# Will this change to a Trainium2 kernel pass its check?

The kernel runs 3 model parts in a row (switch, bloom560, glmedge) on the 8 cores of one Trainium2 chip. It is written with Tile and Bass and kept as a source tree under src/, which a build step joins into one file. The check builds it, runs it in the instruction-level simulator with the race detector on, and compares the outputs with a reference. The source before the change passes.

## The change

~~~diff
--- a/src/bloom560/prepare.py
+++ b/src/bloom560/prepare.py
@@ -2,7 +2,6 @@
 from src.common import columns
 from src.common.arena import BF
 from src.common.kernel import ACTF, ALU
-from src.common.warm import warm
 def zero(k):
     a, g = k.a, k.nc.gpsimd
     for tile in (a.gx2, a.bx2):
@@ -43,11 +42,10 @@
 def biases(k):
     nc, a, v, pe, dve = k.nc, k.a, k.nc.vector, k.pe, k.dve
     pe.wait(v, pe(columns.turn(k, a.bank(7))))
-    warm(k, 3, 4)
     cols = dve(v.tensor_copy(a.cols[:], a.bank(7).bitcast(BF)[:, 0 : columns.NT]))
     dve.wait(nc.tensor, cols)
+    pad(k)
     for m in range(3):
-        warm(k, 3, 2)
         out = a.bank(7)[:, m : m + 1]
         for t in range(KIN):
             nc.tensor.matmul(out, a.wraw2[:, m, t, :], a.ba2[:, t : t + 1], start=t == 0, stop=False)
--- a/src/bloom560/sections.py
+++ b/src/bloom560/sections.py
@@ -13,25 +13,24 @@
         k, "bloom_norm",
         pe="ps comb back_in ident z2 zeros",
         act="ps zeros y0b mv2 z2t",
-        dve="ps y0b st2 mv2 z2 qa2 qb2 v2",
+        dve="ps y0b st2 mv2 z2",
     ):
         touch(k, pe="comb", act="z2t", dve="y0b z2")
         k.act.wait(k.nc.scalar, k.act(k.nc.scalar.activation(k.a.y0b[:, 767:768], k.a.zeros[:, 0:1], ACTF.Copy)))
         front.norm(k, *combine.combine(k))
         finished(k, k.dve, "z2t")
-        prepare.pad(k)
 def attend(k):
     with section(
         k, "bloom_attention",
         pe="ps ident vrows wraw2 ba2 wext2 bx2 wqkv2 zall2_0 zall2_1 vt2 qa2 qb2 k2 p2 pt2 v2 nat2 zeros",
         act="ps zeros bias2 qa2 vt2 v2 s2 negm2 p2 pt2 mix2",
-        dve="ps cols bias2 qb2 k2 alibi2 negm2 s2 pt2 rec2 nat2 mix2",
+        dve="ps cols bias2 qa2 qb2 k2 v2 alibi2 negm2 s2 pt2 rec2 nat2 mix2",
         pool="strip3",
     ):
         glm_front.constants(k)
         touch(k, pe="wqkv2", act="qa2 vt2 v2 p2", dve="k2 qb2 s2 mix2")
         biases = prepare.biases(k)
-        warm(k, 3, 9)
+        warm(k, 3, 10)
         rest(k, "z2t")
         load.load_up(k, (6,))
         k.dve.wait(k.nc.sync, biases)
@@ -52,7 +51,7 @@
         rest(k, "mix2")
         late = load.load_down(k, range(4, 8))
         outproj.begin(k)
-        warm(k, 2, 7)
+        warm(k, 2, 4)
         ticks = outproj.project(k)
         k.pe.wait(nc.sync, ticks[-1])
         loaded = glm_load.load_gate_up(k) | {"g": gain}
--- a/src/common/softmax.py
+++ b/src/common/softmax.py
@@ -1,5 +1,6 @@
 from src.common.arena import BF
 from src.common.kernel import ACTF, ALU
+from src.common.warm import warm
 COLUMNS = (slice(0, 65), slice(65, 130))
 def spread(half, i, n, turned):
     if n == 4:
@@ -128,11 +129,14 @@
         self.mix(n - 3)
         self.turn(n - 1, slice(1, 2))
         self.copy(n - 1)
+        warm(self.k, 1, 1)
         self.send(n - 8, 4)
         self.mix(n - 2)
         self.normalize(n - 4, 3)
         self.mix(n - 1)
+        warm(self.k, 1, 2)
         self.send(n - 4, 3, on_act=True)
         self.normalize(n - 1, 1)
         self.send(n - 1, 1)
+        warm(self.k, 1, 5)
 
--- a/src/glmedge/sections.py
+++ b/src/glmedge/sections.py
@@ -1,5 +1,4 @@
 from src.common.order import finished, section
-from src.common.stream import rest
 from src.common.warm import touch, warm
 from src.glmedge import mlp
 def feed(k):
@@ -12,7 +11,7 @@
         k.nc.scalar.preload_act_table_set("silu_and_others")
         touched = touch(k, pe="w3g own3 y1b", act="x4 gate3 part3_0", spare=4)
         mlp.residual(k)
-        warm(k, 3, 11)
+        warm(k, 3, 5)
         turned = mlp.turn(k)
         k.pe.wait(k.nc.sync, k.pe.n)
         warm(k, 3, 3)
@@ -24,6 +23,5 @@
         mlp.add_up(k, 0)
         finished(k, k.act, "y2_0")
         finished(k, k.dve, "y2_0")
-        mlp.add_up(k, 1)
-        rest(k, "part3_1")
+        k.pe.wait(k.nc.sync, mlp.add_up(k, 1))
 
--- a/src/schedule.py
+++ b/src/schedule.py
@@ -27,9 +27,9 @@
         exchange(k, [(a.x4n[:], a.z4[1:32:2, :])], repeat="R j f -> S (R j) f")
         y1.send()
         glm.feed(k)
-        on_rank0(k, lambda: y0.store(range(4)))
+        on_rank0(k, lambda: (y0.store(range(4)), y1.own(), y1.store(range(2))))
         exchange(k, [(a.parts3_0[:], a.part3_0[:]), (a.parts3_1[:], a.part3_1[:])], rearrange="R (S j) f -> S (R j) f", sizes=dict(j=16))
         glm.finish(k)
-        on_rank0(k, lambda: (y1.own(), y1.store(range(4))))
+        on_rank0(k, lambda: y1.store(range(2, 4)))
         blocks_to_rank0(k, [(a.y2_0, a.y2all_0, slice(0, 1024)), (a.y2_1, a.y2all_1, slice(1024, 2048))], k.outs[2])
 
--- a/src/switch/sections.py
+++ b/src/switch/sections.py
@@ -89,7 +89,6 @@
         k.pool.wait(nc.scalar, zeros)
         k.pool.wait(nc.tensor, late)
         attention.Attention(k, x, ones, {0: [*keys, (k.dve, own)], 1: [(k.act, first_v)]}).run()
-        warm(k, 0, 4)
 def dispatch(k):
     a = k.a
     with section(
~~~

## Review

The change moves prepare.pad from the norm section into biases, retires or adds warm calls, replaces rest on part3_1 with a wait, and reorders y1 stores. What does src/bloom560/prepare.py read and write in pad, zero and biases, and which engines do it?

~~~text
$ cat -n src/bloom560/prepare.py | sed -n '1,80p'
1	from src.bloom560.config import BIG, KIN
2	from src.common import columns
3	from src.common.arena import BF
4	from src.common.kernel import ACTF, ALU
5	from src.common.warm import warm
6	def zero(k):
7	    a, g = k.a, k.nc.gpsimd
8	    for tile in (a.gx2, a.bx2):
9	        g.memset(tile[:], 0.0)
10	    return k.pool(g.memset(a.wext2[:, :, 4:6, :], 0.0))
11	def pad(k):
12	    a, v = k.a, k.nc.vector
13	    v.memset(a.qa2[64:128, :], 0.0)
14	    v.memset(a.qb2[0:64, :], 0.0)
15	    k.dve(v.memset(a.v2[:, :, :, 64:65], 1.0))
16	def alongside(k):
17	    a, g, v, s, pool, dve, act = k.a, k.nc.gpsimd, k.nc.vector, k.nc.scalar, k.pool, k.dve, k.act
18	    ints = a.alibi2[:, 1, :].bitcast(a.counti.dtype)
19	    pool.wait(v, pool(g.iota(ints, pattern=[[1, 1024]], base=-896, channel_multiplier=-1)))
20	    dve.wait(v, dve(v.tensor_scalar_mul(a.alibi2[:, 0, :], ints, a.slope2[:, 0:1])))
21	    yield
22	    scaled = dve(v.tensor_scalar_mul(a.alibi2[:, 1, :], ints, a.slope2[:, 1:2]))
23	    yield
24	    dve.wait(g, scaled)
25	    for h in range(2):
26	        out = a.alibi2[:, h, :]
27	        last = g.affine_select(out=out, in_=out, pattern=[[-1, 1024]], compare_op=ALU.is_ge, fill=-BIG, base=896, channel_multiplier=1)
28	    pool(last)
29	    for f, b in ((a.ga2f, a.ga2), (a.gx2f, a.gx2), (a.gm2f, a.gm2)):
30	        v.tensor_copy(f[:], b[:])
31	    cast = dve(v.tensor_copy(a.bm2f[:], a.bm2[:]))
32	    dve.wait(s, cast)
33	    dve.wait(v, cast)
34	    scaled = None
35	    for t in range(KIN + 1):
36	        if scaled is not None:
37	            act.wait(v, scaled)
38	            out = a.wqkv2[0:43, t - 1, :, :]
39	            dve(v.scalar_tensor_tensor(out, a.wext2[0:43, :, t - 1, :], a.gx2f[0:43, t - 1 : t], out, op0=ALU.mult, op1=ALU.add))
40	        if t < KIN:
41	            scaled = act(s.activation(a.wqkv2[:, t, :, :], a.wraw2[:, :, t, :], ACTF.Copy, scale=a.ga2f[:, t : t + 1]))
42	        yield
43	def biases(k):
44	    nc, a, v, pe, dve = k.nc, k.a, k.nc.vector, k.pe, k.dve
45	    pe.wait(v, pe(columns.turn(k, a.bank(7))))
46	    warm(k, 3, 4)
47	    cols = dve(v.tensor_copy(a.cols[:], a.bank(7).bitcast(BF)[:, 0 : columns.NT]))
48	    dve.wait(nc.tensor, cols)
49	    for m in range(3):
50	        warm(k, 3, 2)
51	        out = a.bank(7)[:, m : m + 1]
52	        for t in range(KIN):
53	            nc.tensor.matmul(out, a.wraw2[:, m, t, :], a.ba2[:, t : t + 1], start=t == 0, stop=False)
54	        for t in range(KIN):
55	            last = nc.tensor.matmul(out, a.wext2[0:43, m, t, :], a.bx2[0:43, t : t + 1], start=False, stop=t == KIN - 1)
56	    pe.wait(v, pe(last))
57	    dve.wait(v, cols)
58	    at = columns.AT["bloom560_b_q"]
59	    dve.wait(v, dve(v.tensor_tensor(a.bias2[:, 0:3], a.bank(7)[:, 0:3], a.cols[:, at : at + 3], op=ALU.add)))
60	    return dve(v.tensor_scalar(a.bias2[:, 3:4], a.bias2[:, 0:1], 0.125, None, op0=ALU.mult))
~~~

In src/bloom560/prepare.py pad (lines 11-15) writes qa2, qb2 and v2 on VectorE with no wait; biases (43-60) never waits on it. What does src/bloom560/sections.py order between those writes and the rest of attention?

~~~text
$ cat -n src/bloom560/sections.py | sed -n '1,80p'
1	from src.bloom560 import attention, front, load, mlp, outproj, prepare
2	from src.common.kernel import ACTF
3	from src.common.norm import LN_EXP
4	from src.common.order import finished, section
5	from src.common.stream import rest
6	from src.common.warm import touch, warm
7	from src.glmedge import front as glm_front
8	from src.glmedge import load as glm_load
9	from src.glmedge import mlp as glm_mlp
10	from src.switch import combine
11	def begin(k):
12	    with section(
13	        k, "bloom_norm",
14	        pe="ps comb back_in ident z2 zeros",
15	        act="ps zeros y0b mv2 z2t",
16	        dve="ps y0b st2 mv2 z2 qa2 qb2 v2",
17	    ):
18	        touch(k, pe="comb", act="z2t", dve="y0b z2")
19	        k.act.wait(k.nc.scalar, k.act(k.nc.scalar.activation(k.a.y0b[:, 767:768], k.a.zeros[:, 0:1], ACTF.Copy)))
20	        front.norm(k, *combine.combine(k))
21	        finished(k, k.dve, "z2t")
22	        prepare.pad(k)
23	def attend(k):
24	    with section(
25	        k, "bloom_attention",
26	        pe="ps ident vrows wraw2 ba2 wext2 bx2 wqkv2 zall2_0 zall2_1 vt2 qa2 qb2 k2 p2 pt2 v2 nat2 zeros",
27	        act="ps zeros bias2 qa2 vt2 v2 s2 negm2 p2 pt2 mix2",
28	        dve="ps cols bias2 qb2 k2 alibi2 negm2 s2 pt2 rec2 nat2 mix2",
29	        pool="strip3",
30	    ):
31	        glm_front.constants(k)
32	        touch(k, pe="wqkv2", act="qa2 vt2 v2 p2", dve="k2 qb2 s2 mix2")
33	        biases = prepare.biases(k)
34	        warm(k, 3, 9)
35	        rest(k, "z2t")
36	        load.load_up(k, (6,))
37	        k.dve.wait(k.nc.sync, biases)
38	        load.load_up(k, (2, 7))
39	        load.load_row_biases(k)
40	        load.load_down(k, range(4))
41	        attention.attention(k, biases)
42	def feed(k):
43	    nc = k.nc
44	    with section(
45	        k, "bloom_mlp",
46	        pe="ps zeros ones brow2 ident y0b got2 wo2 z3 h3t hid2 y1b " + " ".join(f"wd2_{i}" for i in range(8)),
47	        act="ps zeros mv2 shift2 z3 h3t gm2f bm2f hid2 cols r3 gate3",
48	        dve="g3 g3f w3u",
49	    ):
50	        gain = glm_load.load_gain(k)
51	        touch(k, pe="wo2 wu2_0 wu2_3 wu2_6 wu2_2 wu2_7 wd2_0 wd2_1", act="hid2", dve="z3 h3t")
52	        rest(k, "mix2")
53	        late = load.load_down(k, range(4, 8))
54	        outproj.begin(k)
55	        warm(k, 2, 7)
56	        ticks = outproj.project(k)
57	        k.pe.wait(nc.sync, ticks[-1])
58	        loaded = glm_load.load_gate_up(k) | {"g": gain}
59	        ready = outproj.norm(k, ticks)
60	        glm_front.own_rows(k)
61	        finished(k, k.dve, "own3")
62	        gelu = mlp.up(k, ready)
63	        finished(k, k.pe, *(f"wu2_{i}" for i in range(8)))
64	        k.pe.wait(nc.sync, k.pe.n)
65	        glm_load.load_down(k)
66	        nc.scalar.preload_act_table_set(LN_EXP)
67	        glm_mlp.fold(k, loaded, "gate", range(8))
68	        done = mlp.down(k, gelu, late)
69	        warm(k, 3, 10)
70	        glm_front.scale(k, glm_front.round_rows(k, done))
71	        finished(k, k.dve, *"ps st2 mv2 shift2 z3 h3t gm2f bm2f junk3 r3 strip3 w3g z4".split())
72	        glm_mlp.fold(k, loaded, "up", range(8))
~~~

In src/bloom560/sections.py touch (line 32) precedes biases and hence the moved pad; act lists qa2 and v2, dve qb2. What does touch in src/common/warm.py do to those tiles, and what does warm write and where?

~~~text
$ cat -n src/common/warm.py | sed -n '1,70p'
1	from src.common.kernel import ACTF
2	def warm(k, bank, n):
3	    out = k.a.bank(bank) if isinstance(bank, int) else bank
4	    for _ in range(n):
5	        k.nc.tensor.matmul(out, k.a.zeros[:, 0:128], k.a.zeros[:], start=True, stop=True)
6	def touch(k, pe="", act="", dve="", bank=7, spare=6):
7	    nc, column = k.nc, k.a.first_column
8	    for name in pe.split():
9	        nc.tensor.matmul(k.a.bank(bank)[0:1, 0:1], column(name), k.a.zeros[:, 0:1], start=True, stop=True)
10	    for names, eng, c, row in ((act, nc.scalar, k.act, 0), (dve, nc.vector, k.dve, 32)):
11	        cells = [column(name) for name in names.split()] + [k.a.bank(spare)[row : row + 1, 0:1]]
12	        for cell in cells:
13	            rows = slice(0, 128) if cell.shape[0] == 128 else slice(row, row + 1)
14	            last = eng.activation(cell, k.a.zeros[rows, 0:1], ACTF.Copy) if eng is nc.scalar else eng.memset(cell, 0.0)
15	        c.wait(eng, c(last))
16	    return k.dve.n
~~~

The same lines of src/bloom560/sections.py leave open what section and finished mean to Tile's ordering. How does src/common/order.py treat the listed tiles per engine, and what does it refuse?

~~~text
$ cat -n src/common/order.py | sed -n '1,80p'
1	from contextlib import contextmanager
2	class Counter:
3	    def __init__(self, tc, name, engine):
4	        self.sem, self.engine, self.n = tc.alloc_semaphore(name), engine, 0
5	        self.seen = {}
6	    def __call__(self, ins, by=1):
7	        ins.then_inc(self.sem, by)
8	        self.n += by
9	        return self.n
10	    def wait(self, engine, tick):
11	        if tick > self.seen.get(engine, 0):
12	            engine.wait_ge(self.sem, tick)
13	            self.seen[engine] = tick
14	    def reset(self):
15	        self.n, self.seen = 0, {}
16	def finished(k, counter, *names):
17	    k.early.setdefault((counter.sem, counter.n), []).extend(getattr(k.a, x)[:] for x in names)
18	@contextmanager
19	def section(k, name, **uses):
20	    counters = dict(pe=k.pe, act=k.act, dve=k.dve, pool=k.pool)
21	    for c in counters.values():
22	        c.reset()
23	    k.stream.reset()
24	    k.early, done = {}, {}
25	    with k.tc.tile_critical(name=name, done=done):
26	        yield
27	        for which, names in uses.items():
28	            c = counters[which]
29	            assert c.n, (name, which)
30	            done.setdefault((c.sem, c.n), []).extend(getattr(k.a, x)[:] for x in names.split())
31	        for key, tensors in (*k.early.items(), *k.stream.done.items()):
32	            done.setdefault(key, []).extend(tensors)
~~~

The change adds three warm calls in src/common/softmax.py on bank 1. Which banks does the softmax pipeline use, and on which engine orders do the new warm matmuls depend?

~~~text
$ cat -n src/common/softmax.py | sed -n '1,80p'
1	from src.common.arena import BF
2	from src.common.kernel import ACTF, ALU
3	COLUMNS = (slice(0, 65), slice(65, 130))
4	def spread(half, i, n, turned):
5	    if n == 4:
6	        return [(half.rearrange("p s (b j) -> p b s j", b=2), turned.rearrange("p (b s j) -> p b s j", b=2, s=8))]
7	    pairs, at = [], 0
8	    while n:
9	        m, b, s = 2 - i % 2 if n > 1 else 1, i // 2, 4 * (i % 2)
10	        pairs.append((half[:, s : s + 4 * m, 32 * b : 32 * b + 32], turned[:, at : at + 128 * m].rearrange("p (s j) -> p s j", j=32)))
11	        i, n, at = i + m, n - m, at + 128 * m
12	    return pairs
13	class Units:
14	    key = v = s = p = pt = nat = negm = rec = back = None
15	    units = on_dve = ()
16	    def __init__(self, k):
17	        self.k, self.t, self.last = k, {}, len(self.units) - 1
18	    def wait(self, engine, *key):
19	        counter, tick = self.t[key]
20	        counter.wait(engine, tick)
21	    def mixed(self, u):
22	        return (6 + u // 4 % 2 if u < self.last else 7 - u // 4 % 2), self.units[u][1] % 4
23	    def halves(self, u):
24	        n = self.units[u][2] // 128
25	        mid = (n + 1) // 2 if u == self.last else n
26	        return [(i, lo, hi, bank) for i, lo, hi, bank in ((0, 0, mid, 4 + u % 2), (1, mid, n, 0)) if lo < hi]
27	    def score(self, u):
28	        k, nc, (head, tile, n) = self.k, self.k.nc, self.units[u]
29	        if u >= 2:
30	            self.wait(nc.tensor, "max", u - 2)
31	        out = k.a.bank(2 * (u % 2), 2)
32	        for x in range(0, n, 512):
33	            last = nc.tensor.matmul(out[:, x : min(n, x + 512)], self.q(head, tile), self.key[:, x : min(n, x + 512)], start=True, stop=True)
34	        self.t["score", u] = k.pe, k.pe(last)
35	    def maximum(self, u):
36	        k, v, (head, tile, n) = self.k, self.k.nc.vector, self.units[u]
37	        self.wait(v, "score", u)
38	        if u >= 2:
39	            self.wait(v, "exp", u - 2, 0)
40	        self.t["max", u] = k.dve, k.dve(v.tensor_tensor_reduce(
41	            out=self.s[:, u % 2, 0:n], in0=k.a.bank(2 * (u % 2), 2)[:, 0:n], in1=self.bias(head, tile, n), scale=-1.0, scalar=3.0e38,
42	            op0=ALU.add, op1=ALU.min, accum_out=self.negm[:, u : u + 1],
43	        ))
44	    def exp(self, u):
45	        k, s = self.k, self.k.nc.scalar
46	        self.wait(s, "max", u)
47	        if u >= 2:
48	            self.wait(s, "turn", u - 2, 0)
49	        for i, lo, hi, _ in self.halves(u):
50	            x = slice(128 * lo, 128 * hi)
51	            self.t["exp", u, i] = k.act, k.act(s.activation(self.p[:, u % 2, x], self.s[:, u % 2, x], ACTF.Exp, bias=self.negm[:, u : u + 1], scale=-1.0))
52	    def turn(self, u, only=slice(None)):
53	        k, nc = self.k, self.k.nc
54	        for i, lo, hi, bank in self.halves(u)[only]:
55	            self.wait(nc.tensor, "exp", u, i)
56	            if u >= 2:
57	                self.wait(nc.tensor, *(("max", u - 1) if i else ("copy", u - 2, 0)))
58	            for j in range(lo, hi):
59	                last = nc.tensor.transpose(k.a.bank(bank, dtype=BF)[:, 128 * (j - lo) : 128 * (j - lo) + 128], self.weights(self.p[:, u % 2, :], j), k.a.ident[:])
60	            self.t["turn", u, i] = k.pe, k.pe(last)
61	    def copy(self, u):
62	        k, nc = self.k, self.k.nc
63	        on_dve = u in self.on_dve or u == self.last
64	        eng, c, copy = (nc.vector, k.dve, nc.vector.tensor_copy) if on_dve else (nc.scalar, k.act, nc.scalar.copy)
65	        for i, lo, hi, bank in self.halves(u):
66	            self.wait(eng, "turn", u, i)
67	            if u >= 2 and not i:
68	                self.wait(eng, "mix", u - 2)
69	            self.t["copy", u, i] = c, c(copy(self.pt[:, u % 2, 128 * lo : 128 * hi], k.a.bank(bank, dtype=BF)[:, 0 : 128 * (hi - lo)]))
70	    def mix(self, u):
71	        k, nc, (bank, place), taken = self.k, self.k.nc, self.mixed(u), COLUMNS[self.units[u][0]]
72	        if u % 4 == 0 and u >= 8:
73	            self.wait(nc.tensor, "sent", u - 8)
74	        if u == self.last:
75	            self.wait(nc.tensor, "sent", u - 7)
76	        out, v, n = k.a.bank(bank)[:, 128 * place : 128 * place + 65], self.v[:].rearrange("p j h e -> p j (h e)"), self.units[u][2] // 128
77	        for i, lo, hi, _ in self.halves(u):
78	            self.wait(nc.tensor, "copy", u, i)
79	            for j in range(lo, hi):
80	                last = nc.tensor.matmul(out, self.pt[:, u % 2, 128 * j : 128 * j + 128], v[:, j, taken], start=j == 0, stop=j == n - 1)
~~~

pad on VectorE shares qa2 and v2 with touch on ScalarE; touch writes first_column(name). What shape does first_column have in src/common/arena.py?

~~~text
$ cat -n src/common/arena.py | sed -n '1,40p'
1	from concourse import mybir
2	BF, F32, I32 = mybir.dt.bfloat16, mybir.dt.float32, mybir.dt.int32
3	SIZE = {BF: 2, F32: 4, I32: 4}
4	BYTES = 210_944
5	W0 = 0
6	WD2, WU2, WO2, WQ2 = 0, 65_536, 131_072, 147_456
7	A0 = 158_208
8	C0 = 206_848
9	def nbytes(free, dtype):
10	    n = SIZE[dtype]
11	    for x in free:
12	        n *= x
13	    return n
14	class Arena:
15	    def __init__(self, tc, *plans):
16	        nc = tc.nc
17	        nc.alloc_sbuf_tensor("arena", [128, BYTES], mybir.dt.uint8)
18	        base = nc.sbuf_base - BYTES
19	        self.plan = {}
20	        for plan in plans:
21	            for name, (offset, free, dtype) in plan.items():
22	                assert name not in self.plan and offset % 32 == 0 and offset + nbytes(free, dtype) <= BYTES, name
23	                self.plan[name] = (offset, free, dtype)
24	                setattr(self, name, nc.alloc_sbuf_tensor_at(name, [128, *free], dtype, offset=base + offset))
25	        self.ps = nc.alloc_psum_tensor("ps", [128, 4096], F32)
26	    def first_column(self, name):
27	        column = getattr(self, name)[:]
28	        while len(column.shape) > 2:
29	            column = column[:, 0]
30	        return column[:, 0:1]
31	    def bank(self, b, n=1, dtype=F32):
32	        view = self.ps[:, 512 * b : 512 * (b + n)]
33	        return view if dtype == F32 else view.bitcast(dtype)
34	def stack(base, *items, end=BYTES):
35	    plan, at = {}, base
36	    for name, free, dtype in items:
37	        plan[name] = (at, free, dtype)
38	        at += -(-nbytes(free, dtype) // 32) * 32
39	    assert at <= end, (items[-1][0], at, end)
40	    return plan
~~~

Which lines of docs name tile_critical or block_collective?

~~~text
$ grep -rnE 'tile_critical|block_collective' docs
(library or docs, not printed)
~~~

first_column (arena.py 26-30) keeps 128 partitions, so the ScalarE touch writes qa2[0:128, 0:1], overlapping pad's VectorE memset of qa2[64:128, :]. Does columns.turn, run before pad, make PE wait on ScalarE?

~~~text
$ cat -n src/common/columns.py | sed -n '1,16p'
1	from src.common.arena import BF
2	TURNED = (("bloom560_b_up", 32), ("bloom560_b_q", 1), ("bloom560_b_k", 1), ("bloom560_b_v", 1))
3	AT, NT = {}, 0
4	for _name, _n in TURNED:
5	    AT[_name] = NT
6	    NT += _n
7	def direct(k, tile, name, n, first=0, rows=128):
8	    vec = k.ins[name][:]
9	    return k.stream.load(tile, tile[0:rows, 0:n], vec[first : first + rows * n].rearrange("(p c) -> p c", c=n))
10	def load_turned(k):
11	    rows = k.a.vrows
12	    return [k.stream.load(rows, rows[AT[name] : AT[name] + n, :], k.ins[name][:].rearrange("(c p) -> c p", p=128)) for name, n in TURNED]
13	def turn(k, out):
14	    return k.nc.tensor.transpose(out.bitcast(BF)[:, 0:NT], k.a.vrows[0:NT, :], k.a.ident[0:NT, 0:NT])
15	def turned(a, name, i=0):
16	    return a.cols[:, AT[name] + i : AT[name] + i + 1]
~~~

The grep in docs pointed to programming-models/02-tile.md lines 118, 128 and 140 on critical sections. What does the page say of waits and of done?

~~~text
$ cat -n docs/trainium-docs/programming-models/02-tile.md | sed -n '114,185p'
(library or docs, not printed)
~~~

columns.turn holds no ScalarE wait; docs 02-tile.md says Tile puts no waits between a body's own instructions. A ScalarE write of zero and a VectorE write of zero to qa2[64:128, 0] may count as a race despite equal values. The open question is the detector: which lib lines define its conflict rule for two writes?

~~~text
$ grep -rnE '(class|def) .*[Rr]ace|write.after.write|WriteWrite|both.*writes? the same' lib/concourse
(library or docs, not printed)
~~~

The grep in lib pointed to lib/concourse/race_detector.pyi lines 41 and 112; none of the waits shown puts VectorE or PE behind the ScalarE touch before pad. What conflict rule does the detector state, by clocks or by values?

~~~text
$ cat -n lib/concourse/race_detector.pyi | sed -n '36,115p'
(library or docs, not printed)
~~~

race_detector.pyi names per-engine clocks (line 74) and shows no rule that excuses equal values; its general conflict rule was not shown. The unordered qa2 writes weigh most. Does the check on the changed kernel report a data race there?

## Verdict

1. The change moves prepare.pad from bloom_norm into biases, after cols. Its VectorE memset writes qa2[64:128, :] (prepare.py 13).
2. Section attend touches qa2 on ScalarE first (sections.py 32). first_column keeps 128 partitions (arena.py 26-30), so warm.py 13-14 write qa2[0:128, 0:1]; the overlap is qa2[64:128, 0:1].
3. Before, pad lay in an earlier section that listed qa2 under dve, and under done= later code that depends on a body's use of a listed tile waits for the listed value (02-tile.md). Now both writes lie in one body, and Tile puts no waits between a body's own instructions.
4. ScalarE waits on its own touch (warm.py 15). Ahead of pad, VectorE waits on its touch and on columns.turn (prepare.py 45), a PE transpose with no wait on the ScalarE touch (columns.py 14). Nothing printed orders the two writes. Both write zero, so values agree, but a clock-based detector likely reports it.
5. qb2 is touched by VectorE; the v2 touch reaches element 0 and pad column 64, so these do not overlap.
6. Tail warms use bank 1. Its maximum of unit n-2 is awaited by PE (softmax.py 57). Warms after the last PE tick against next-section bank users stay partly open.
7. The part3_1 rest becomes a SyncE wait on PE. The earlier y1.store follows y1.send (schedule.py 28). SyncE blocking there and semaphore reuse stay open, weighed low.

Forecast: data race.

## The check

~~~text
tile_stack_switch_bloom560_glmedge.py: 40 modules, 1707 lines
E   concourse.bass_interp.WorkerRaceCondition: Worker process crashed during simulation: 1 (exit code 1), 2 (exit code 1), 3 (exit code 1), 4 (exit code 1), 5 (exit code 1), 6 (exit code 1), 7 (exit code 1), 8 (exit code 1)
E   Worker 1 raised bass_rust.RaceCondition: Single-core race (core 0)
E   WRITE(timed_kernel/qa2_203) without proper synchronization with prior op WRITE(timed_kernel/qa2_203) which is Activation instruction #89, but this WRITE is only synchronized with Activation instructions through #88.
E   Prior Instruction I-1999 : ACT Activation out=[dt.bfloat16@timed_kernel/qa2_203_set:[[1024, 128], [1, 1]]] in=[dt.bfloat16@timed_kernel/zeros_105_set:[[512, 128], [1, 1]], 0, 1, 0] func=ActivationFunctionType.Copy  layer=timed_kernel
E   Current Instruction I-2015 : DVE Memset out=[dt.uint32@timed_kernel/qa2_203_set+32768:[[512, 64], [1, 512]]] mode=Const constant=0  layer=timed_kernel
E   Prior WRITE AP: PhysicalAccessPattern(ap=[[1024, 128], [1, 1]], offset=0, dtype=dt.bfloat16, dynamic_ap_info=None, memref='timed_kernel/qa2_203', memsetref='timed_kernel/qa2_203_set', shape_register=None, bass_ap=None)
E   Current WRITE AP: PhysicalAccessPattern(ap=[[512, 64], [1, 512]], offset=32768, dtype=dt.uint32, dynamic_ap_info=None, memref='timed_kernel/qa2_203', memsetref='timed_kernel/qa2_203_set', shape_register=None, bass_ap=None)
E   Shadow view of prior WRITE:542
E   Shadow view of current WRITE:1010
E   Prior Instruction Traceback:
E     File "test_sim_stack_switch_bloom560_glmedge.py", line 1161, in test_tile_stack_switch_bloom560_glmedge
E       _rtest()
E     File "test_sim_stack_switch_bloom560_glmedge.py", line 867, in test_tile_stack_switch_bloom560_glmedge
E       _ret = tile_stack_switch_bloom560_glmedge_kernel(tc, ins, outs)
E     File "src/main.py:29, in tile_stack_switch_bloom560_glmedge_kernel
E       schedule__run(k)
E     File "src/schedule.py:22, in schedule__run
E       bloom560_sections__attend(k)
E     File "src/bloom560/sections.py:31, in bloom560_sections__attend
E       common_warm__touch(k, pe="wqkv2", act="qa2 vt2 v2 p2", dve="k2 qb2 s2 mix2")
E     File "src/common/warm.py:14, in common_warm__touch
E       last = eng.activation(cell, k.a.zeros[rows, 0:1], common_kernel__ACTF.Copy) if eng is nc.scalar else eng.memset(cell, 0.0)
E   Current Instruction Traceback:
E     File "test_sim_stack_switch_bloom560_glmedge.py", line 1161, in test_tile_stack_switch_bloom560_glmedge
E       _rtest()
E     File "test_sim_stack_switch_bloom560_glmedge.py", line 867, in test_tile_stack_switch_bloom560_glmedge
E       _ret = tile_stack_switch_bloom560_glmedge_kernel(tc, ins, outs)
E     File "src/main.py:29, in tile_stack_switch_bloom560_glmedge_kernel
E       schedule__run(k)
E     File "src/schedule.py:22, in schedule__run
E       bloom560_sections__attend(k)
E     File "src/bloom560/sections.py:32, in bloom560_sections__attend
E       biases = bloom560_prepare__biases(k)
E     File "src/bloom560/prepare.py:47, in bloom560_prepare__biases
E       bloom560_prepare__pad(k)
E     File "src/bloom560/prepare.py:12, in bloom560_prepare__pad
E       v.memset(a.qa2[64:128, :], 0.0)
E   caused by RuntimeError: in instruction I-2015: OpDebugInfo(OpDebugInfoData { op_name: None, tensorizer_id: None, filename: Some("tile_stack_switch_bloom560_glmedge.py"), lineno: Some(740), bass_funcname: Some("bloom560_prepare__pad"), kernel_name: Some("test_tile_stack_switch_bloom560_glmedge:timed_kernel"), 
E   (The other workers' errors are in this exception's `raised`, and on stderr.)
1 failed
~~~

## Finding the cause

The check reports DVE Memset I-2015 (pad, line 13 of the base file) unordered with ACT Activation I-1999 (touch, warm.py 14) on qa2. With pad gone from bloom_norm, is the last VectorE access there still covered by a counted tick in front.norm?

~~~text
$ cat -n src/bloom560/front.py | sed -n '1,30p'
1	from src.bloom560.config import EPS, KIN
2	from src.common.arena import BF
3	from src.common.kernel import ACTF, ALU
4	from src.common.warm import warm
5	def norm(k, first, rest):
6	    nc, a, v, s, dve, act = k.nc, k.a, k.nc.vector, k.nc.scalar, k.dve, k.act
7	    warm(k, 4, 8)
8	    k.pe.wait(v, first)
9	    v.bn_stats(out=a.st2[:, 0, :], in_=a.ps[:, 0:256])
10	    two = dve(v.bn_stats(out=a.st2[:, 1, :], in_=a.ps[:, 256:512]))
11	    k.pe.wait(s, rest)
12	    three = act(s.copy(a.y0b[:, 512:768], a.ps[:, 512:768]))
13	    dve.wait(s, two)
14	    rounded = act(s.copy(a.y0b[:, 0:512], a.ps[:, 0:512]))
15	    dve.wait(v, two)
16	    v.tensor_copy(a.st2[:, 3, :], a.st2[:, 0, :])
17	    act.wait(v, three)
18	    dve.wait(v, dve(v.bn_stats(out=a.st2[:, 2, :], in_=a.y0b[:, 512:768])))
19	    dve.wait(s, dve(v.bn_aggr(out=a.mv2[:], in_=a.st2[:, 0:4, :])))
20	    act.wait(s, act(s.activation(a.mv2[:, 1:2], a.mv2[:, 1:2], ACTF.Ln, bias=EPS)))
21	    act.wait(v, act(s.activation(a.mv2[:, 1:2], a.mv2[:, 1:2], ACTF.Exp, scale=-0.5)))
22	    act.wait(v, rounded)
23	    dve.wait(nc.tensor, dve(v.tensor_scalar(a.z2[:], a.y0b[:], a.mv2[:, 0:1], a.mv2[:, 1:2], op0=ALU.subtract, op1=ALU.mult)))
24	    for i, (eng, counter, copy) in enumerate(((s, act, s.copy), (v, dve, v.tensor_copy))):
25	        zt = a.bank(2 + i, dtype=BF)[:, 0:384]
26	        for t in range(3):
27	            last = nc.tensor.transpose(zt[:, 128 * t : 128 * t + 128], a.z2[:, 3 * i + t :: KIN], a.ident[:])
28	        k.pe.wait(eng, k.pe(last))
29	        out = a.z2t[:, :, 3 * i : 3 * i + 3, :].rearrange("p c k j -> p k c j")
30	        counter(copy(out, zt.rearrange("p (k c j) -> p k c j", k=3, c=2)))
~~~

The other workers may have named further races in the same run. Which distinct race or conflict messages does check.log hold besides the one on qa2?

~~~text
$ grep -rnE 'WRITE\(|READ\(|PsumBank|SemaphoreRace' check.log
527:E   WRITE(timed_kernel/qa2_203) without proper synchronization with prior op WRITE(timed_kernel/qa2_203) which is Activation instruction #89, but this WRITE is only synchronized with Activation instructions through #88.
~~~

A patch can sit in biases, ahead of pad. What are the exact lines of the changed biases around the pad call?

~~~text
$ cat -n src/bloom560/prepare.py | sed -n '40,58p'
40	            scaled = act(s.activation(a.wqkv2[:, t, :, :], a.wraw2[:, :, t, :], ACTF.Copy, scale=a.ga2f[:, t : t + 1]))
41	        yield
42	def biases(k):
43	    nc, a, v, pe, dve = k.nc, k.a, k.nc.vector, k.pe, k.dve
44	    pe.wait(v, pe(columns.turn(k, a.bank(7))))
45	    cols = dve(v.tensor_copy(a.cols[:], a.bank(7).bitcast(BF)[:, 0 : columns.NT]))
46	    dve.wait(nc.tensor, cols)
47	    pad(k)
48	    for m in range(3):
49	        out = a.bank(7)[:, m : m + 1]
50	        for t in range(KIN):
51	            nc.tensor.matmul(out, a.wraw2[:, m, t, :], a.ba2[:, t : t + 1], start=t == 0, stop=False)
52	        for t in range(KIN):
53	            last = nc.tensor.matmul(out, a.wext2[0:43, m, t, :], a.bx2[0:43, t : t + 1], start=False, stop=t == KIN - 1)
54	    pe.wait(v, pe(last))
55	    dve.wait(v, cols)
56	    at = columns.AT["bloom560_b_q"]
57	    dve.wait(v, dve(v.tensor_tensor(a.bias2[:, 0:3], a.bank(7)[:, 0:3], a.cols[:, at : at + 3], op=ALU.add)))
58	    return dve(v.tensor_scalar(a.bias2[:, 3:4], a.bias2[:, 0:1], 0.125, None, op0=ALU.mult))
~~~

front.py line 30 counts the last VectorE copy in bloom_norm, so that section stays covered; check.log names just the qa2 pair in all its race lines. Does a VectorE wait on the ScalarE touch tick, placed before pad, let the check pass?

The message names two writes of qa2 in bloom_attention: ACT Activation I-1999, from touch (src/common/warm.py line 14), on all 128 partitions of column 0, and DVE Memset I-2015, from pad, on qa2[64:128, :]. They overlap at qa2[64:128, 0:1]. VectorE is synchronized with ScalarE through instruction #88, and the touch is #89. Moving pad into biases brought both into one section body, and Tile puts no waits between a body's own instructions; before, pad ran in bloom_norm and the section boundary ordered the later touch behind it. The ScalarE tick at the end of touch is awaited by ScalarE itself, and columns.turn gives VectorE a PE tick with no wait on that ScalarE tick behind it. The added line pad(k) in biases set off the race.

~~~diff
--- a/src/bloom560/prepare.py
+++ b/src/bloom560/prepare.py
@@ -44,6 +44,7 @@
     pe.wait(v, pe(columns.turn(k, a.bank(7))))
     cols = dve(v.tensor_copy(a.cols[:], a.bank(7).bitcast(BF)[:, 0 : columns.NT]))
     dve.wait(nc.tensor, cols)
+    k.act.wait(v, k.act.n)
     pad(k)
     for m in range(3):
         out = a.bank(7)[:, m : m + 1]
~~~

The race on qa2 should disappear, since VectorE waits for the ScalarE tick that ends touch before the memsets of pad. The check likely passes; the remaining risk is a further hazard that the first stop hid, likely at the tail warms or the SyncE wait on PE.

~~~text
tile_stack_switch_bloom560_glmedge.py: 40 modules, 1708 lines
Relative error of output 0 in the simulator: 4.140e-03
Relative error of output 1 in the simulator: 6.874e-03
Relative error of output 2 in the simulator: 7.983e-03
1 passed
~~~

## Why

The change calls pad inside biases (src/bloom560/prepare.py), so its VectorE memset of qa2[64:128, :] lies in section bloom_attention, together with the ScalarE write by touch of column 0 of qa2 on all 128 partitions. The two overlap at qa2[64:128, 0:1], and ahead of pad VectorE had no wait on the ScalarE tick that ends touch. The check stopped with a RaceCondition naming ACT Activation I-1999 and DVE Memset I-2015. With one line added, k.act.wait(v, k.act.n) before pad(k), and the rest of the change kept, the check passed, so the missing order was the cause. In these runs the two qa2 writes failed in one section without a wait between them, and held there once VectorE waited for touch's tick.

Read before the verdict: src/bloom560/prepare.py:1-80, src/bloom560/sections.py:1-80, src/common/warm.py:1-70, src/common/order.py:1-80, src/common/softmax.py:1-80, src/common/arena.py:1-40, src/common/columns.py:1-16, docs/trainium-docs/programming-models/02-tile.md:114-185, lib/concourse/race_detector.pyi:36-115.
